# Will this change to a Trainium2 kernel pass its check?

The kernel runs 3 model parts in a row (ast, sdxl, stablelm) on the 8 cores of one Trainium2 chip. It is written with Tile and Bass and kept as a source tree under src/, which a build step joins into one file. The check builds it, runs it in the instruction-level simulator with the race detector on, and compares the outputs with a reference. The source before the change passes.

## The change

~~~diff
--- a/src/ast/plan.py
+++ b/src/ast/plan.py
@@ -36,7 +36,7 @@
         Buffer("a.xin", [SHARD, cfg.WIDTH], BF16, "setup", "setup"),
         Buffer("a.x", [SHARD, cfg.WIDTH], F32, "setup", "a1.sum"),
         Buffer("y0", [SHARD, cfg.WIDTH], BF16, "a1.sum", "a.publish"),
-        Buffer("y0.all", [SHARD, CORES - 1, cfg.WIDTH], BF16, "s.sum", "l.end"),
+        Buffer("y0.all", [SHARD, CORES - 1, cfg.WIDTH], BF16, "a.publish", "s.cross"),
         *(b for i in range(cfg.LAYERS) for b in layer(i)),
     ]
 
--- a/src/common/exchange.py
+++ b/src/common/exchange.py
@@ -16,10 +16,10 @@
                     count += group.remote_dma_broadcast_einops(dst, src, remote_sem=arrived, **{kind: pattern})
                 held = settle and i == len(waves) - 1
                 self.last = group.wait_inc(arrived, count, acquire=[dst for dst, _ in wave], block_collective=held)
-    def gather(self, pairs, settle=False):
-        self.send([[pair] for pair in pairs], "repeat", "R p f -> S p R f", settle)
-    def swap(self, waves):
-        self.send(waves, "rearrange", "R p S f -> S p R f")
+    def gather(self, pairs):
+        self.send([[pair] for pair in pairs], "repeat", "R p f -> S p R f")
+    def swap(self, waves, settle=False):
+        self.send(waves, "rearrange", "R p S f -> S p R f", settle)
     def among_four(self, waves):
         tc, targets = self.env.tc, [dst[:, 1:, :] for dst, _ in waves]
         self.sent += 1
@@ -41,10 +41,11 @@
         for arm in self.env.tc.SwitchCoreId([mybir.EngineType.SP]):
             if arm.logical % CORES == 0:
                 work(self.env.nc.sync)
-    def to_first(self, pairs):
+    def to_first(self, pairs, pause=0):
         tc, targets = self.env.tc, [dst for dst, _ in pairs]
         self.sent += 1
         with (
+            tc.manual_schedule(engines={mybir.EngineType.Pool}),
             tc.issue_after(self.last.ins),
             tc.collective(replica_groups=EVERYONE, shared_outs=targets, sems=len(pairs), stream=("first", self.sent)) as group,
         ):
@@ -55,7 +56,9 @@
                 first = CoreAddress.from_physical(chip[0])
                 if not rank:
                     group.wait_entry_barrier(synchronizes=[])
-                for arrived, (dst, src) in zip(group.sems, pairs):
+                for i, (arrived, (dst, src)) in enumerate(zip(group.sems, pairs)):
+                    if rank and i and pause:
+                        self.env.nc.gpsimd.nop(cycle_cnt=pause)
                     if rank:
                         group.remote_dma(dst[:, rank - 1, :], src, remote_sem=arrived, pid=first.pnc, routing_id=first.rid, dma_engine_mask=masks[rank])
                     else:
--- a/src/common/publish.py
+++ b/src/common/publish.py
@@ -1,6 +1,9 @@
 from src.common.shapes import SHARD
+CHUNKS, PAUSE = 8, 1800
 def rows(env, out, mine, others):
-    env.exchange.to_first([(others, mine)])
+    chunk = mine.shape[1] // CHUNKS
+    cuts = [slice(i * chunk, (i + 1) * chunk) for i in range(CHUNKS)]
+    env.exchange.to_first([(others[:, :, cut], mine[:, cut]) for cut in cuts], PAUSE)
     env.exchange.on_first(
         lambda queue: (
             queue.dma_start(out=out[:SHARD, :], in_=mine),
--- a/src/schedule.py
+++ b/src/schedule.py
@@ -1,8 +1,8 @@
 STAGES = (
     ["setup", "a0.norm", "a.vectors", "a0.qkv", "a0.attn", "s.vectors", "l.vectors", "a0.out", "a0.mnorm", "a0.up", "a0.down", "s.columns", "a0.sum"]
     + ["a1.norm", "s.memory", "a1.qkv", "a1.attn", "a1.out", "a1.mnorm", "a1.up", "a1.down", "a1.sum"]
-    + ["s.norm", "s.heads", "l.tables", "s.qkv", "s.attn", "s.out", "s.cross", "s.cout", "s.mnorm", "s.up", "s.down", "s.sum"]
-    + ["l.norm", "l.qkv", "l.attn", "a.publish", "s.publish", "l.out", "l.end"]
+    + ["s.norm", "s.heads", "l.tables", "s.qkv", "s.attn", "s.out", "a.publish", "s.cross", "s.cout", "s.mnorm", "s.up", "s.down", "s.sum"]
+    + ["l.norm", "s.publish", "l.qkv", "l.attn", "l.out", "l.end"]
 )
 FIRST, LAST = STAGES[0], STAGES[-1]
 NEXT_GO = ("s.wdown",)
--- a/src/sdxl/plan.py
+++ b/src/sdxl/plan.py
@@ -54,6 +54,6 @@
         Buffer("s.hid", [PART, cfg.HIDDEN, quad.TOKENS], BF16, "s.up", "s.up"),
         *shares.buffers("s", WAVES, "s.mnorm", "s.sum"),
         Buffer("y1", [SHARD, cfg.NEXT_WIDTH], BF16, "s.sum", "s.publish"),
-        Buffer("y1.all", [SHARD, CORES - 1, cfg.WIDTH], BF16, "s.sum", "l.end"),
+        Buffer("y1.all", [SHARD, CORES - 1, cfg.WIDTH], BF16, "s.sum", "l.attn"),
     ]
 
--- a/src/stablelm/attention.py
+++ b/src/stablelm/attention.py
@@ -16,7 +16,7 @@
 def share(env):
     y, width = env.tile("y1"), env.tile("s.x").shape[1]
     env.nc.vector.tensor_copy(y[:, width:], y[:, : cfg.WIDTH - width])
-    env.exchange.swap([[(env.tile("l.back")[:], y[:].rearrange("p (s c) -> p s c", s=CORES))]])
+    env.exchange.swap([[(env.tile("l.back")[:], y[:].rearrange("p (s c) -> p s c", s=CORES))]], settle=True)
 def attend(env, cols):
     mixed = [env.tile(f"l.m{j}") for j in range(BLOCKS)]
     outs = [mixed[i // 2][i % 2 * HEAD : (i % 2 + 1) * HEAD, :] for i in range(cfg.HEADS)]
@@ -28,7 +28,7 @@
         work.run([lambda i=i: heads.scores(i) for i in (0, 1)])
         heads.run()
 def send(env):
-    env.exchange.gather([(env.tile(f"l.mall{j}")[:], env.tile(f"l.m{j}")[:]) for j in range(BLOCKS)], settle=True)
+    env.exchange.gather([(env.tile(f"l.mall{j}")[:], env.tile(f"l.m{j}")[:]) for j in range(BLOCKS)])
 def out(env):
     weight, back, odd = env.tile("l.wo"), env.tile("l.back"), env.tile("l.odd")
     with Section(env, "l_out") as s:
~~~

## Review

The change touches the exchange, the publish step, stage order and buffer lifetimes. How does src/common/exchange.py send, hold and wait on semaphores before the change?

~~~text
$ cat -n src/common/exchange.py | sed -n '1,80p'
1	from concourse import bass, mybir
2	from concourse.libnrt import CoreAddress, get_dma_mask_from_physical, logical_to_physical_core_id
3	from src.common.shapes import CORES
4	EVERYONE = [list(range(CORES))]
5	PEERS = {1: 0x000F, 2: 0x03F0, 3: 0xFC00}
6	class Exchange:
7	    def __init__(self, env):
8	        self.env, self.last, self.sent = env, None, 0
9	    def send(self, waves, kind, pattern, settle=False):
10	        tc = self.env.tc
11	        targets = [dst for wave in waves for dst, _ in wave]
12	        with tc.collective(replica_groups=EVERYONE, shared_outs=targets, sems=len(waves)) as group:
13	            for i, (arrived, wave) in enumerate(zip(group.sems, waves)):
14	                count = 0
15	                for dst, src in wave:
16	                    count += group.remote_dma_broadcast_einops(dst, src, remote_sem=arrived, **{kind: pattern})
17	                held = settle and i == len(waves) - 1
18	                self.last = group.wait_inc(arrived, count, acquire=[dst for dst, _ in wave], block_collective=held)
19	    def gather(self, pairs, settle=False):
20	        self.send([[pair] for pair in pairs], "repeat", "R p f -> S p R f", settle)
21	    def swap(self, waves):
22	        self.send(waves, "rearrange", "R p S f -> S p R f")
23	    def among_four(self, waves):
24	        tc, targets = self.env.tc, [dst[:, 1:, :] for dst, _ in waves]
25	        self.sent += 1
26	        with tc.collective(replica_groups=EVERYONE, shared_outs=targets, sems=len(waves), stream=("four", self.sent)) as group:
27	            for arm in tc.SwitchCoreId([mybir.EngineType.Pool]):
28	                here = arm.logical - arm.logical % CORES
29	                for arrived, (dst, source) in zip(group.sems, waves):
30	                    transfers = []
31	                    for k, engines in PEERS.items():
32	                        there = logical_to_physical_core_id(here + (arm.logical % CORES ^ k), arm.node_id_4)
33	                        assert engines & get_dma_mask_from_physical(arm.pa.phys, there) == engines
34	                        core = CoreAddress.from_physical(there)
35	                        place = bass.Dst(dst[:, k, :], rid=core.rid, pnc=core.pnc, write_sem=arrived.sem)
36	                        transfers.append(bass.RemoteDMATransfer(dma_engine_mask=engines, src=source(k), dst=place))
37	                    group.remote_dma_fused(transfers)
38	            for arrived, target in zip(group.sems, targets):
39	                self.last = group.wait_inc(arrived, sum(engines.bit_count() for engines in PEERS.values()), acquire=[target])
40	    def on_first(self, work):
41	        for arm in self.env.tc.SwitchCoreId([mybir.EngineType.SP]):
42	            if arm.logical % CORES == 0:
43	                work(self.env.nc.sync)
44	    def to_first(self, pairs):
45	        tc, targets = self.env.tc, [dst for dst, _ in pairs]
46	        self.sent += 1
47	        with (
48	            tc.issue_after(self.last.ins),
49	            tc.collective(replica_groups=EVERYONE, shared_outs=targets, sems=len(pairs), stream=("first", self.sent)) as group,
50	        ):
51	            for arm in tc.SwitchCoreId([mybir.EngineType.Pool]):
52	                rank = arm.logical % CORES
53	                chip = [logical_to_physical_core_id(arm.logical - rank + r, arm.node_id_4) for r in range(CORES)]
54	                masks = [get_dma_mask_from_physical(core, chip[0]) for core in chip]
55	                first = CoreAddress.from_physical(chip[0])
56	                if not rank:
57	                    group.wait_entry_barrier(synchronizes=[])
58	                for arrived, (dst, src) in zip(group.sems, pairs):
59	                    if rank:
60	                        group.remote_dma(dst[:, rank - 1, :], src, remote_sem=arrived, pid=first.pnc, routing_id=first.rid, dma_engine_mask=masks[rank])
61	                    else:
62	                        group.wait_inc(arrived, sum(mask.bit_count() for mask in masks[1:]), acquire=[dst])
~~~

The file shows that to_first issues after self.last, that in it only core 0's arm calls wait_entry_barrier and wait_inc, and that settle passes block_collective on the last wave. Which lines in src use to_first, on_first, rows, swap, gather, among_four, publish, settle or self.last?

~~~text
$ grep -rnE 'to_first|on_first|rows\(|swap\(|gather\(|among_four|publish|settle|\.last\b|manual_schedule|issue_after|\.collective\(' src
src/sdxl/cross.py:35:def rows(env, half):
src/sdxl/cross.py:73:    rows(env, 0)
src/sdxl/cross.py:77:    rows(env, 1)
src/sdxl/layer.py:1:from src.common import publish
src/sdxl/layer.py:19:        "s.norm": lambda: (attention.gather(env), enter(env, env.tile("y0"))),
src/sdxl/layer.py:25:        "s.mnorm": lambda: mlp.gather(env),
src/sdxl/layer.py:29:        "s.publish": lambda: publish.rows(env, env.outs[1], env.tile("y1")[:, : cfg.WIDTH], env.tile("y1.all")[:]),
src/sdxl/mlp.py:14:def gather(env):
src/sdxl/plan.py:56:        Buffer("y1", [SHARD, cfg.NEXT_WIDTH], BF16, "s.sum", "s.publish"),
src/sdxl/memory.py:17:    env.exchange.gather([(keys, mine[:, :EACH]), (values, mine[:, EACH:])])
src/sdxl/attention.py:15:def gather(env):
src/sdxl/attention.py:52:    env.exchange.swap([places, [(middle[:], outs[4][:])]])
src/schedule.py:5:    + ["l.norm", "l.qkv", "l.attn", "a.publish", "s.publish", "l.out", "l.end"]
src/common/norm.py:14:        self.last = self.s.do("dve", self.env.nc.vector.bn_stats, out=self.slot(), in_=view, needs=needs)
src/common/norm.py:17:        self.last = self.s.do("dve", self.env.nc.vector.tensor_copy, self.slot(), src, needs=(self.last,))
src/common/norm.py:21:        both = s.do("dve", nc.vector.bn_aggr, out=self.work[: self.rows, MEAN : MEAN + 2], in_=stats, needs=(self.last,))
src/common/section.py:18:        self.last = {e: {} for e in ENGINES}
src/common/section.py:28:            for name, value in self.last[engine].items():
src/common/section.py:48:            self.last[engine][name] = self.count[engine]
src/common/publish.py:2:def rows(env, out, mine, others):
src/common/publish.py:3:    env.exchange.to_first([(others, mine)])
src/common/publish.py:4:    env.exchange.on_first(
src/common/arena.py:6:        self.first, self.last = first, last
src/common/arena.py:14:    spans = {b.name: (number[b.first], number[b.last]) for b in buffers}
src/common/shares.py:29:        self.env.exchange.among_four([(dst, lambda k, src=src: src[:, k, :]) for dst, src in pairs])
src/common/gathered.py:24:        self.env.exchange.gather([(dst[:].rearrange(flat[0]), src[:].rearrange(flat[1])) for dst, src in zip(self.every, self.sent)])
src/common/exchange.py:8:        self.env, self.last, self.sent = env, None, 0
src/common/exchange.py:9:    def send(self, waves, kind, pattern, settle=False):
src/common/exchange.py:12:        with tc.collective(replica_groups=EVERYONE, shared_outs=targets, sems=len(waves)) as group:
src/common/exchange.py:17:                held = settle and i == len(waves) - 1
src/common/exchange.py:18:                self.last = group.wait_inc(arrived, count, acquire=[dst for dst, _ in wave], block_collective=held)
src/common/exchange.py:19:    def gather(self, pairs, settle=False):
src/common/exchange.py:20:        self.send([[pair] for pair in pairs], "repeat", "R p f -> S p R f", settle)
src/common/exchange.py:21:    def swap(self, waves):
src/common/exchange.py:23:    def among_four(self, waves):
src/common/exchange.py:26:        with tc.collective(replica_groups=EVERYONE, shared_outs=targets, sems=len(waves), stream=("four", self.sent)) as group:
src/common/exchange.py:39:                self.last = group.wait_inc(arrived, sum(engines.bit_count() for engines in PEERS.values()), acquire=[target])
src/common/exchange.py:40:    def on_first(self, work):
src/common/exchange.py:44:    def to_first(self, pairs):
src/common/exchange.py:48:            tc.issue_after(self.last.ins),
(54 lines in all)
~~~

The grep showed rows called from src/sdxl/layer.py line 29 and to_first called in src/common/publish.py, with 14 further lines cut off. Buffers get spans from stage numbers in src/common/arena.py. How does the arena place buffers, and does it check overlaps of y0.all and y1.all with other live tiles?

~~~text
$ cat -n src/common/arena.py | sed -n '1,60p'
1	from src.common.shapes import F32
2	ALIGN = 64
3	class Buffer:
4	    def __init__(self, name, shape, dtype, first, last):
5	        self.name, self.shape, self.dtype = name, shape, dtype
6	        self.first, self.last = first, last
7	        size = 4 if dtype == F32 else 2
8	        for n in shape[1:]:
9	            size *= n
10	        self.bytes = -(-size // ALIGN) * ALIGN
11	        self.offset = None
12	def place(buffers, stages):
13	    number = {s: i for i, s in enumerate(stages)}
14	    spans = {b.name: (number[b.first], number[b.last]) for b in buffers}
15	    length = {name: hi - lo for name, (lo, hi) in spans.items()}
16	    orders = (
17	        lambda b: (-length[b.name], -b.bytes),
18	        lambda b: (-b.bytes, -length[b.name]),
19	        lambda b: -b.bytes * (length[b.name] + 1),
20	        lambda b: (length[b.name] < len(stages) // 2, -b.bytes),
21	        lambda b: (length[b.name] < len(stages) // 2, spans[b.name][0], -b.bytes),
22	        lambda b: (length[b.name] < len(stages) // 4, -b.bytes, spans[b.name][0]),
23	    )
24	    key = min(orders, key=lambda key: fit(sorted(buffers, key=key), spans))
25	    return fit(sorted(buffers, key=key), spans)
26	def fit(ordered, spans):
27	    done, top = [], 0
28	    for b in ordered:
29	        lo, hi = spans[b.name]
30	        busy = sorted((o.offset, o.offset + o.bytes) for o in done if spans[o.name][0] <= hi and lo <= spans[o.name][1])
31	        at = 0
32	        for start, end in busy:
33	            if at + b.bytes <= start:
34	                break
35	            at = max(at, end)
36	        b.offset = at
37	        done.append(b)
38	        top = max(top, at + b.bytes)
39	    return top
40	class Arena:
41	    def __init__(self, tc, stack, buffers, stages, limit):
42	        used = place(buffers, stages)
43	        assert used <= limit, f"SBUF plan takes {used} of {limit} bytes per partition"
44	        self.used, self.buffers, self.live = used, {b.name: b for b in buffers}, {}
45	        assert len(self.buffers) == len(buffers)
46	        self.by_tensor, self.turn = {}, dict.fromkeys(GROUPS, 0)
47	        self.pool = stack.enter_context(tc.sbuf_pool(name="arena", bufs=1))
48	        self.psum_pool = stack.enter_context(tc.psum_pool(name="banks", bufs=1))
49	    def known(self, tile):
50	        self.by_tensor[tile[:].tensor.name] = tile
51	        return tile
52	    def tile(self, name):
53	        if name not in self.live:
54	            b = self.buffers[name]
55	            self.live[name] = self.known(self.pool.tile(b.shape, b.dtype, name=name.replace(".", "_"), offset=b.offset))
56	        return self.live[name]
57	    def banks(self, first, shape, dtype=F32):
58	        return self.known(self.psum_pool.tile(shape, dtype, name=f"bank{first}", offset=first * BANK_BYTES))
59	    def psum(self, group, shape, dtype=F32):
60	        firsts = GROUPS[group]
~~~

src/common/arena.py places buffers first-fit with spans inclusive of both end stages, so two buffers with overlapping spans cannot share bytes. The change moves a.publish before s.cross and s.publish before l.qkv. What else does src/schedule.py set, such as the order of stages?

~~~text
$ cat -n src/schedule.py | sed -n '1,18p'
1	STAGES = (
2	    ["setup", "a0.norm", "a.vectors", "a0.qkv", "a0.attn", "s.vectors", "l.vectors", "a0.out", "a0.mnorm", "a0.up", "a0.down", "s.columns", "a0.sum"]
3	    + ["a1.norm", "s.memory", "a1.qkv", "a1.attn", "a1.out", "a1.mnorm", "a1.up", "a1.down", "a1.sum"]
4	    + ["s.norm", "s.heads", "l.tables", "s.qkv", "s.attn", "s.out", "s.cross", "s.cout", "s.mnorm", "s.up", "s.down", "s.sum"]
5	    + ["l.norm", "l.qkv", "l.attn", "a.publish", "s.publish", "l.out", "l.end"]
6	)
7	FIRST, LAST = STAGES[0], STAGES[-1]
8	NEXT_GO = ("s.wdown",)
9	def run(env, work, loads):
10	    assert set(work) == set(STAGES), set(work) ^ set(STAGES)
11	    for stage in STAGES:
12	        before = env.stream.signals
13	        with env.nc.named_scope(stage):
14	            work[stage]()
15	            for name, make in loads:
16	                if env.arena.buffers[name].first == stage:
17	                    behind = env.stream.signals if env.stream.signals > before else 0
18	                    env.stream.load(name.replace(".", "_"), make(), env.stream.signals + 1 if name in NEXT_GO else behind)
~~~

Hazards: slot counts once the ring comes round after an arm-only wait, new byte neighbours of y0.all and y1.all, Pool order with pauses, and the moved settle. What do docs say on manual_schedule and issue_after?

~~~text
$ grep -rnE 'manual_schedule|manual schedule|issue_after|block_collective|ring of|collective semaphores|remote_dma\b|nop\(' docs
(library or docs, not printed)
~~~

The docs hits pointed to 02-tile.md line 184 for manual_schedule and 556 for issue_after. What does the manual region promise and refuse, and can its Pool order cause a cycle with waits?

~~~text
$ cat -n docs/trainium-docs/programming-models/02-tile.md | sed -n '182,232p'
(library or docs, not printed)
~~~

The page says that, under the default scheduler, a manual region issues a listed engine's instructions in the written order with Tile's waits still added, and that the build ends in a deadlock report where the written order leaves an instruction waiting for a pool slot which nothing but a later one on its own engine gives back. The stage loop loads weights through env.stream with go numbers. How does src/common/stream.py order a weight load against earlier users of the bytes?

~~~text
$ cat -n src/common/stream.py | sed -n '1,18p'
1	RING = 8
2	class Stream:
3	    def __init__(self, env):
4	        self.env, self.turn, self.signals = env, 0, 0
5	        self.ring = [env.tc.alloc_semaphore(f"stream{i}") for i in range(RING)]
6	        self.go = env.tc.alloc_semaphore("stream_go")
7	    def signal(self):
8	        self.env.nc.tensor.sem_inc(self.go, 1)
9	        self.signals += 1
10	    def load(self, name, loads, behind):
11	        queue, arrived = self.env.nc.sync, self.ring[self.turn % RING]
12	        self.turn += 1
13	        tiles = {view.tensor.name: self.env.arena.by_tensor[view.tensor.name] for view, _ in loads}
14	        with self.env.tc.tile_critical(name="load_" + name, done={(arrived, 16 * len(loads)): [t[:] for t in tiles.values()]}):
15	            if behind:
16	                queue.wait_ge(self.go, behind)
17	            for view, source in loads:
18	                queue.dma_start(out=view, in_=source).then_inc(arrived, 16)
~~~

Stream loads sit on the sync queue with raw waits on stream_go, raised by PE, and s.wdown waits for a signal one ahead; publish DMAs use that same queue. Which sdxl buffers begin or end around s.out, s.cross and l.norm, and could they neighbour y0.all or y1.all?

~~~text
$ cat -n src/sdxl/plan.py | sed -n '1,58p'
1	from src.common import columns, gathered, quad, shares
2	from src.common.arena import Buffer
3	from src.common.heads import HALF
4	from src.common.shapes import BF16, CORES, F32, HEAD, PART, SHARD
5	from src.sdxl import config as cfg
6	COLUMNS = 6 * cfg.COLS + 2 * cfg.HIDDEN
7	WAVES = (4, 3, 2, 1)
8	def memory():
9	    each = cfg.WIDTH // CORES
10	    return [
11	        Buffer("s.wckv", [PART, cfg.MEM_COLS, 2 * each], BF16, "a0.up", "s.memory"),
12	        Buffer("s.memr", [PART, cfg.MEM_COLS * PART], BF16, "a0.up", "s.memory"),
13	        Buffer("s.mem", [PART, cfg.MEM_COLS, PART], BF16, "s.memory", "s.memory"),
14	        Buffer("s.kv", [PART, 2 * each], BF16, "s.memory", "a1.qkv"),
15	        Buffer("s.keys", [PART, CORES, each], BF16, "a0.up", "s.heads"),
16	        Buffer("s.values", [PART, CORES, each], BF16, "a0.up", "s.heads"),
17	        Buffer("s.ck", [HEAD + 1, 2, cfg.COLS, cfg.MEM], BF16, "s.heads", "s.cross"),
18	        Buffer("s.cv", [PART, 2 * cfg.COLS, HEAD + 1], BF16, "s.heads", "s.cross"),
19	    ]
20	def cross():
21	    pairs = cfg.WIDTH // PART
22	    return [
23	        Buffer("s.wcq", [PART, cfg.COLS, cfg.WIDTH], BF16, "s.qkv", "s.cross"),
24	        Buffer("s.wco", [PART, cfg.COLS, cfg.WIDTH], BF16, "s.out", "s.cout"),
25	        Buffer("s.cn", [SHARD, cfg.WIDTH], BF16, "s.out", "s.cross"),
26	        Buffer("s.ch", [PART, cfg.COLS, SHARD], BF16, "s.out", "s.cross"),
27	        Buffer("s.cq", [HEAD + 1, 2, pairs, SHARD], BF16, "s.cross", "s.cross"),
28	        Buffer("s.cneg", [SHARD, 2 * pairs], BF16, "s.cross", "s.cross"),
29	        Buffer("s.cp", [PART, 2, pairs, SHARD], BF16, "s.cross", "s.cross"),
30	        Buffer("s.crinv", [SHARD, 2 * pairs], F32, "s.cross", "s.cross"),
31	        Buffer("s.cmix", [SHARD, 2 * pairs, HEAD], BF16, "s.cross", "s.cross"),
32	        *(Buffer(f"s.cm{h}", [PART, cfg.COLS // 2, SHARD], BF16, "s.cross", "s.cout") for h in (0, 1)),
33	    ]
34	def buffers():
35	    return [
36	        *columns.buffers("s", COLUMNS, "s.vectors", "s.columns", "s.sum"),
37	        *(Buffer(f"s.{n}", [1, cfg.WIDTH], BF16, "s.vectors", "s.sum") for n in ("bo", "bco", "bdown")),
38	        *memory(),
39	        *cross(),
40	        Buffer("s.x", [SHARD, cfg.WIDTH], F32, "s.norm", "s.sum"),
41	        Buffer("s.wqkv", [PART, cfg.COLS, 3 * cfg.MINE], BF16, "a1.up", "s.qkv"),
42	        Buffer("s.wof", [PART, CORES, cfg.WIDTH], BF16, "s.qkv", "s.out"),
43	        Buffer("s.wos", [HEAD, CORES // 2, cfg.WIDTH], BF16, "s.qkv", "s.out"),
44	        *(Buffer(f"s.wgate{h}", [PART, cfg.COLS, cfg.HIDDEN // 2 * PART], BF16, stage, "s.up") for h, stage in enumerate(("s.out", "s.cross"))),
45	        *(Buffer(f"s.wup{h}", [PART, cfg.COLS, cfg.HIDDEN // 2 * PART], BF16, stage, "s.up") for h, stage in enumerate(("s.out", "s.cross"))),
46	        Buffer("s.wdown", [PART, cfg.HIDDEN, cfg.WIDTH], BF16, "s.mnorm", "s.up"),
47	        Buffer("s.n1", [SHARD, cfg.WIDTH], BF16, "a1.sum", "s.norm"),
48	        *gathered.buffers("s.1", cfg.COLS, cfg.GATHER_WAVES, SHARD, "a1.sum", "s.qkv", "a1.mnorm"),
49	        *(Buffer(f"s.mu{u}", [HEAD, CORES, HALF], BF16, "s.qkv", "s.out") for u in range(2 * cfg.WHOLE + 1)),
50	        Buffer("s.mf", [PART, CORES, 2, HALF], BF16, "s.attn", "s.out"),
51	        Buffer("s.ms", [HEAD, CORES, HALF], BF16, "s.attn", "s.out"),
52	        Buffer("s.n2", [SHARD, cfg.WIDTH], BF16, "s.cout", "s.mnorm"),
53	        *quad.buffers("s.2", cfg.COLS, cfg.GATHER_WAVES, "s.cout", "s.up", "s.cross"),
54	        Buffer("s.hid", [PART, cfg.HIDDEN, quad.TOKENS], BF16, "s.up", "s.up"),
55	        *shares.buffers("s", WAVES, "s.mnorm", "s.sum"),
56	        Buffer("y1", [SHARD, cfg.NEXT_WIDTH], BF16, "s.sum", "s.publish"),
57	        Buffer("y1.all", [SHARD, CORES - 1, cfg.WIDTH], BF16, "s.sum", "l.end"),
58	    ]
~~~

The plan shows s.wdown starts at s.mnorm and that s.n2 starts at s.cout, the stage after y0.all now ends. Hazard: publish DMA behind the s.wdown wait on sync. Where are stream signals raised, and which code uses transposes, sync DMAs or manual ordering?

~~~text
$ grep -rnE '\.signal\(\)|signals|nc\.sync|transpose|tile_critical|add_manual_dep|high_priority|dma_start|EngineType\.|WIDTH\b.*= [0-9]|CHUNK' src
src/sdxl/cross.py:67:        nc.tensor.transpose(turned[:, j, :], flat[:, at : at + PART], env.tile("ident")[:SHARD, :SHARD])
src/sdxl/config.py:3:WIDTH = 1280
src/sdxl/config.py:4:NEXT_WIDTH = 2048
src/sdxl/memory.py:10:            nc.tensor.transpose(turned[:, j, :], raw[:, (first + j) * PART : (first + j + 1) * PART], env.tile("ident")[:])
src/sdxl/memory.py:26:            nc.tensor.transpose(turned[:, j, :], flat[:, (first + j) * PART : (first + j + 1) * PART], env.tile("ident")[:])
src/sdxl/weights.py:39:        env.stream.load("s_vectors", self.loads + rows, env.stream.signals)
src/schedule.py:12:        before = env.stream.signals
src/schedule.py:17:                    behind = env.stream.signals if env.stream.signals > before else 0
src/schedule.py:18:                    env.stream.load(name.replace(".", "_"), make(), env.stream.signals + 1 if name in NEXT_GO else behind)
src/common/section.py:22:        self.body = self.env.tc.tile_critical(name=self.name, done=self.done)
src/common/publish.py:6:            queue.dma_start(out=out[:SHARD, :], in_=mine),
src/common/publish.py:7:            queue.dma_start(out=out[SHARD:, :].rearrange("(r p) c -> p r c", p=SHARD), in_=others),
src/common/stream.py:4:        self.env, self.turn, self.signals = env, 0, 0
src/common/stream.py:9:        self.signals += 1
src/common/stream.py:11:        queue, arrived = self.env.nc.sync, self.ring[self.turn % RING]
src/common/stream.py:14:        with self.env.tc.tile_critical(name="load_" + name, done={(arrived, 16 * len(loads)): [t[:] for t in tiles.values()]}):
src/common/stream.py:18:                queue.dma_start(out=view, in_=source).then_inc(arrived, 16)
src/common/rows.py:19:                env.stream.signal()
src/common/consts.py:19:    nc.sync.dma_start(out=raw[:], in_=table[:, :])
src/common/columns.py:21:            queue.dma_start(out=place, in_=view)
src/common/columns.py:26:        nc.tensor.transpose(turned[:], env.tile(f"{self.tag}.rows")[: self.count, :], env.tile("ident")[: self.count, : self.count])
src/common/exchange.py:27:            for arm in tc.SwitchCoreId([mybir.EngineType.Pool]):
src/common/exchange.py:41:        for arm in self.env.tc.SwitchCoreId([mybir.EngineType.SP]):
src/common/exchange.py:43:                work(self.env.nc.sync)
src/common/exchange.py:51:            for arm in tc.SwitchCoreId([mybir.EngineType.Pool]):
src/ast/config.py:4:WIDTH = 768
src/ast/layer.py:22:    env.nc.sync.dma_start(out=env.tile("a.xin")[:], in_=env.ins["ast_x"][:, :])
src/ast/weights.py:31:        self.first.start(self.env.nc.sync)
src/stablelm/config.py:2:WIDTH = 2048
src/stablelm/attention.py:53:            queue.dma_start(out=out[:, : cfg.MINE], in_=mine)
src/stablelm/attention.py:54:            queue.dma_start(out=out[:, cfg.MINE :].rearrange("p (r c) -> p r c", c=cfg.MINE), in_=others)
src/stablelm/weights.py:18:        env.stream.load("l_vectors", self.loads + rotary.sources(env), env.stream.signals)
src/stablelm/rotary.py:43:            nc.tensor.transpose(columns[:LOW, at : at + size], angles[:size, i, b, :], env.tile("ident")[:size, :size])
~~~

The grep showed that signal is called in src/common/rows.py line 19, transposes are on nc.tensor, and the widths 768 and 1280 divide by 8 into 96 and 160. y0 and y1 now end earlier, at the moved publish stages. Where in src are y0, y1, their all tiles, l.back, share, attend, send and out used?

~~~text
$ grep -rnE '"y[01]|l\.back|l\.mall|share\(|attention\.|l\.norm|"l\.(qkv|attn|out|end)"|settle' src
src/sdxl/layer.py:12:    return attention.follow(env, cols, (env.tile("a.x")[:], env.tile("y0")[:]))
src/sdxl/layer.py:19:        "s.norm": lambda: (attention.gather(env), enter(env, env.tile("y0"))),
src/sdxl/layer.py:20:        "s.qkv": lambda: attention.attend(env),
src/sdxl/layer.py:21:        "s.attn": lambda: attention.send(env),
src/sdxl/layer.py:22:        "s.out": lambda: attention.out(env, cols),
src/sdxl/layer.py:29:        "s.publish": lambda: publish.rows(env, env.outs[1], env.tile("y1")[:, : cfg.WIDTH], env.tile("y1.all")[:]),
src/sdxl/plan.py:56:        Buffer("y1", [SHARD, cfg.NEXT_WIDTH], BF16, "s.sum", "s.publish"),
src/sdxl/plan.py:57:        Buffer("y1.all", [SHARD, CORES - 1, cfg.WIDTH], BF16, "s.sum", "l.end"),
src/schedule.py:5:    + ["l.norm", "l.qkv", "l.attn", "a.publish", "s.publish", "l.out", "l.end"]
src/common/exchange.py:9:    def send(self, waves, kind, pattern, settle=False):
src/common/exchange.py:17:                held = settle and i == len(waves) - 1
src/common/exchange.py:19:    def gather(self, pairs, settle=False):
src/common/exchange.py:20:        self.send([[pair] for pair in pairs], "repeat", "R p f -> S p R f", settle)
src/ast/layer.py:11:        "a.publish": lambda: publish.rows(env, env.outs[0], env.tile("y0")[:], env.tile("y0.all")[:]),
src/ast/layer.py:12:        "a0.sum": lambda: mlp.add(env, 0, attention.follow(env, 1, cols)),
src/ast/layer.py:16:        for name, stage in (("qkv", attention.attend), ("out", attention.out), ("up", mlp.forward)):
src/ast/layer.py:18:        for name, stage in (("norm", attention.gather), ("attn", attention.send), ("mnorm", mlp.gather), ("down", mlp.send)):
src/ast/layer.py:25:    attention.first(env, cols)
src/ast/plan.py:38:        Buffer("y0", [SHARD, cfg.WIDTH], BF16, "a1.sum", "a.publish"),
src/ast/plan.py:39:        Buffer("y0.all", [SHARD, CORES - 1, cfg.WIDTH], BF16, "s.sum", "l.end"),
src/stablelm/layer.py:5:    return attention.follow(env, cols, (env.tile("s.x")[:], env.tile("y1")[:, : env.tile("s.x").shape[1]]))
src/stablelm/layer.py:10:        "l.norm": lambda: (attention.gather(env), attention.share(env)),
src/stablelm/layer.py:11:        "l.qkv": lambda: attention.attend(env, cols),
src/stablelm/layer.py:12:        "l.attn": lambda: attention.send(env),
src/stablelm/layer.py:13:        "l.out": lambda: attention.out(env),
src/stablelm/layer.py:14:        "l.end": lambda: attention.end(env),
src/stablelm/plan.py:17:        Buffer("l.rotate", [PART, PART], BF16, "l.tables", "l.qkv"),
src/stablelm/plan.py:18:        Buffer("l.mask", [PART, 2, PART], BF16, "l.tables", "l.qkv"),
src/stablelm/plan.py:20:        Buffer("l.odd", [SHARD, WINDOW + PART], BF16, "l.tables", "l.out"),
src/stablelm/plan.py:21:        Buffer("l.cos", [PART, cfg.TOKENS], BF16, "l.tables", "l.qkv"),
src/stablelm/plan.py:22:        Buffer("l.sin", [PART, cfg.TOKENS], BF16, "l.tables", "l.qkv"),
src/stablelm/plan.py:26:        *columns.buffers("l", COLUMNS, "l.vectors", "l.tables", "l.qkv"),
src/stablelm/plan.py:28:        Buffer("l.n", [SHARD, cfg.WIDTH], BF16, "s.sum", "l.norm"),
src/stablelm/plan.py:29:        *gathered.buffers("l", cfg.COLS, cfg.GATHER_WAVES, cfg.SENT, "s.sum", "l.qkv", "s.down"),
src/stablelm/plan.py:30:        Buffer("l.back", [SHARD, CORES, cfg.MINE], BF16, "s.sum", "l.out"),
src/stablelm/plan.py:31:        Buffer("l.wqkv", [PART, cfg.COLS, 3 * cfg.MINE], BF16, "s.up", "l.qkv"),
src/stablelm/plan.py:32:        Buffer("l.wo", [PART, cfg.COLS, cfg.MINE], BF16, "s.up", "l.out"),
src/stablelm/plan.py:33:        *(Buffer(f"l.flat{i}", [PART, cfg.TOKENS], BF16, "l.qkv", "l.qkv") for i in range(4)),
src/stablelm/plan.py:34:        *(Buffer(f"l.{n}{i}", [PART, cfg.TOKENS], BF16, "l.qkv", "l.qkv") for i in range(4) for n in ("straight", "crossed")),
src/stablelm/plan.py:35:        Buffer("l.qbias", [PART, 2], F32, "l.tables", "l.qkv"),
(50 lines in all)
~~~

Those lines show share called in l.norm, before the moved s.publish (the diff shows that it reads y1), and y0 passed to enter in s.norm; no line shown reads either tile after its new end. The lines of src/stablelm/attention.py were cut off. How many semaphores may the collective ring hold, and how do eight slots per publish, instead of one, fit?

~~~text
$ grep -rnE 'COLLECTIVE_(SEM|SLOT|RING)|collective_slots|collective_sem|num_collective|MAX_COLLECTIVE|max_collective' lib/concourse
(library or docs, not printed)
~~~

The grep showed a default of eight ring slots, stub line 484, so eight chunks likely take the whole ring, and it pointed to a check in tile_slot_turns.py at 134 and 220 to 274. What must hold of counts and other cores before a slot is taken again, and what is refused?

~~~text
$ cat -n lib/concourse/tile_slot_turns.py | sed -n '200,279p'
(library or docs, not printed)
~~~

After those lines, the arm-only wait before reuse looks likely to be allowed. The placement sum at s.cross and the order of s.wdown against the publish DMAs on sync were not resolved. Does the changed kernel pass the check?

## Verdict

1. The change sends each publish in eight column chunks with Pool pauses, moves a.publish before s.cross and s.publish before l.qkv, shortens y0.all and y1.all, and moves settle to the swap in l.norm.
2. Chunks: 768 / 8 = 96 and 1280 / 8 = 160 columns leave no tail; each chunk has its own slot, and core 0 acquires each slice (exchange.py 58-62).
3. Counts: the ring defaults to eight slots (tile_rust.pyi 484), so eight chunks likely take all of it. Reuse after the arm-only wait is likely allowed.
4. Bytes: arena.py 30 separates inclusive spans. share reads y1 in l.norm, before s.publish; y0 is read in s.norm, before a.publish. Reuse of y0.all after s.cross likely waits for the publish DMA.
5. Pool: under the default scheduler the manual region keeps the written order, with Tile's waits still added; no later instruction was seen that an earlier one in it needs.
6. Open, and heaviest: the raw s.wdown wait on sync (stream.py 16) could run ahead of the publish DMAs, and a tile on y0.all's bytes could then block PE. Also open: the SBUF sum at s.cross. Both are judged less likely than a pass.

Forecast: passes.

## The check

~~~text
tile_stack_ast_sdxl_stablelm.py: 47 modules, 1870 lines
Relative error of output 0 in the simulator: 3.856e-03
Relative error of output 1 in the simulator: 4.675e-03
Relative error of output 2 in the simulator: 4.691e-03
1 passed
~~~

## What the pass rests on

The check passed with errors of 3.856e-03 to 4.691e-03, but that does not settle why. The safety likely rests most on the acquire of each of the eight chunks ahead of the publish DMA on core 0. What are the exact lines of to_first in the changed src/common/exchange.py?

~~~text
$ cat -n src/common/exchange.py | sed -n '40,66p'
40	    def on_first(self, work):
41	        for arm in self.env.tc.SwitchCoreId([mybir.EngineType.SP]):
42	            if arm.logical % CORES == 0:
43	                work(self.env.nc.sync)
44	    def to_first(self, pairs, pause=0):
45	        tc, targets = self.env.tc, [dst for dst, _ in pairs]
46	        self.sent += 1
47	        with (
48	            tc.manual_schedule(engines={mybir.EngineType.Pool}),
49	            tc.issue_after(self.last.ins),
50	            tc.collective(replica_groups=EVERYONE, shared_outs=targets, sems=len(pairs), stream=("first", self.sent)) as group,
51	        ):
52	            for arm in tc.SwitchCoreId([mybir.EngineType.Pool]):
53	                rank = arm.logical % CORES
54	                chip = [logical_to_physical_core_id(arm.logical - rank + r, arm.node_id_4) for r in range(CORES)]
55	                masks = [get_dma_mask_from_physical(core, chip[0]) for core in chip]
56	                first = CoreAddress.from_physical(chip[0])
57	                if not rank:
58	                    group.wait_entry_barrier(synchronizes=[])
59	                for i, (arrived, (dst, src)) in enumerate(zip(group.sems, pairs)):
60	                    if rank and i and pause:
61	                        self.env.nc.gpsimd.nop(cycle_cnt=pause)
62	                    if rank:
63	                        group.remote_dma(dst[:, rank - 1, :], src, remote_sem=arrived, pid=first.pnc, routing_id=first.rid, dma_engine_mask=masks[rank])
64	                    else:
65	                        group.wait_inc(arrived, sum(mask.bit_count() for mask in masks[1:]), acquire=[dst])
~~~

The result gave line 65, where core 0 acquires each chunk of y0.all or y1.all on its own slot; the publish DMA reads all chunks at once. Does the kernel fail once chunks 1 to 7 are acquired for later writes instead of reads, with sends, counts and slots left as they are?

Line 65 of src/common/exchange.py makes later reads on core 0 wait for each chunk's arrivals, so the publish DMA over y0.all or y1.all follows all eight. With acquire_for_writing for chunks 1 to 7, reads wait for chunk 0 at most, while the senders pause 1800 cycles before each later chunk. The sync queue should then read columns that no peer has written yet, so the check should report a bad read on core 0, or else the race detector a data race on the late remote writes.

~~~diff
--- a/src/common/exchange.py
+++ b/src/common/exchange.py
@@ -62,5 +62,5 @@
                     if rank:
                         group.remote_dma(dst[:, rank - 1, :], src, remote_sem=arrived, pid=first.pnc, routing_id=first.rid, dma_engine_mask=masks[rank])
                     else:
-                        group.wait_inc(arrived, sum(mask.bit_count() for mask in masks[1:]), acquire=[dst])
+                        group.wait_inc(arrived, sum(mask.bit_count() for mask in masks[1:]), **{"acquire_for_writing" if i else "acquire": [dst]})
 
~~~

The build should succeed, and the run should stop on core 0 at the publish DMA of y0.all, likely with a bad read of bytes that are unwritten or last written through another tensor; a data race is second likeliest.

~~~text
tile_stack_ast_sdxl_stablelm.py: 47 modules, 1870 lines
E   concourse.bass_interp.WorkerRaceCondition: Worker process crashed during simulation: 1 (exit code 1)
E   Worker 1 raised bass_rust.RaceCondition: Multi-core race on y0_all_8612: prior op issued by core 1, current op issued by core 0 (detected on core 0)
E   READ(y0_all_8612) without proper synchronization with prior op WRITE(y0_all_8612) that updates collective_0_88 to 96, but this READ only waited on collective_0_88 >= 80. The current op is SDMA packets on HWDGE queue of SP (qSPDynamicHW) engines 0,1,2,3,4,5,6,7,8,9,10,11,12,13,14,15 (#74 on engine 0).
E   Prior Instruction I-8690 :  PL RemoteDMAHostgenTriggerAnt out=[dt.bfloat16@y0_all_8612_set+96:[[5376, 96], [1, 96]]] in=[dt.bfloat16@y0_7766_set+96:[[768, 96], [1, 96]]] local_sem_update=SyncUpdate(sync_type='semaphore', id=129, ant_name='DMAHOSTGEN1_88', update_mode='sem-add-imm', update_value=16, update_reg=None) dma_engine_masks=[65535] alu_ops=[0] n_srcs=[1] n_dsts=[1] dst_core_ids=[4] dst_routing_ids=[0] dst_write_sems=[118] dst_write_sem_names=['collective_0_88'] src_core_ids=[256] src_read_sems=[256] src_read_sem_names=['']  layer=timed_kernel/a.publish
E   Current Instruction I-15918 :  SP DMACopy wait:S[DMAHOSTGEN0_88]>=192 out=[dt.bfloat16@out_0_set+73728:[[768, 96], [73728, 7], [1, 768]]] in=[dt.bfloat16@y0_all_8612_set:[[5376, 96], [768, 7], [1, 768]]] queue=qSPDynamicHW mode=Copy oob_is_err=True cce_op=AluOpType.bypass single_packet=False ant_dge_precooked=True  update:S[DMAHW5_88]+=16 layer=timed_kernel/a.publish
E   Prior WRITE AP: PhysicalAccessPattern(ap=[[5376, 96], [1, 96]], offset=96, dtype=dt.bfloat16, dynamic_ap_info=None, memref='y0_all_8612', memsetref='y0_all_8612_set', shape_register=None, bass_ap=None)
E   Current READ AP: PhysicalAccessPattern(ap=[[5376, 96], [768, 7], [1, 768]], offset=0, dtype=dt.bfloat16, dynamic_ap_info=None, memref='y0_all_8612', memsetref='y0_all_8612_set', shape_register=None, bass_ap=None)
E   Shadow view of prior WRITE:1769
E   Shadow view of current READ:1823
E   Prior Instruction Traceback:
E     File "test_sim_stack_ast_sdxl_stablelm.py", line 1161, in test_tile_stack_ast_sdxl_stablelm
E       _rtest()
E     File "test_sim_stack_ast_sdxl_stablelm.py", line 867, in test_tile_stack_ast_sdxl_stablelm
E       _ret = tile_stack_ast_sdxl_stablelm_kernel(tc, ins, outs)
E     File "src/main.py:47, in tile_stack_ast_sdxl_stablelm_kernel
E       schedule__run(env, work, [*ast_layer__loads(env), *sdxl_layer__loads(env), *stablelm_layer__loads(env)])
E     File "src/schedule.py:14, in schedule__run
E       work[stage]()
E     File "src/ast/layer.py:11, in <lambda>
E       "a.publish": lambda: common_publish__rows(env, env.outs[0], env.tile("y0")[:], env.tile("y0.all")[:]),
E     File "src/common/publish.py:6, in common_publish__rows
E       env.exchange.to_first([(others[:, :, cut], mine[:, cut]) for cut in cuts], common_publish__PAUSE)
E     File "src/common/exchange.py:63, in to_first
E       group.remote_dma(dst[:, rank - 1, :], src, remote_sem=arrived, pid=first.pnc, routing_id=first.rid, dma_engine_mask=masks[rank])
E     File "concourse/tile.py", line 1128, in remote_dma
E   Current Instruction Traceback:
E     File "test_sim_stack_ast_sdxl_stablelm.py", line 1161, in test_tile_stack_ast_sdxl_stablelm
E       _rtest()
E     File "test_sim_stack_ast_sdxl_stablelm.py", line 867, in test_tile_stack_ast_sdxl_stablelm
E       _ret = tile_stack_ast_sdxl_stablelm_kernel(tc, ins, outs)
E     File "src/main.py:47, in tile_stack_ast_sdxl_stablelm_kernel
E       schedule__run(env, work, [*ast_layer__loads(env), *sdxl_layer__loads(env), *stablelm_layer__loads(env)])
E     File "src/schedule.py:14, in schedule__run
E       work[stage]()
E     File "src/ast/layer.py:11, in <lambda>
E       "a.publish": lambda: common_publish__rows(env, env.outs[0], env.tile("y0")[:], env.tile("y0.all")[:]),
E     File "src/common/publish.py:7, in common_publish__rows
E       env.exchange.on_first(
E     File "src/common/exchange.py:43, in on_first
E       work(self.env.nc.sync)
E     File "src/common/publish.py:10, in <lambda>
E       queue.dma_start(out=out[common_shapes__SHARD:, :].rearrange("(r p) c -> p r c", p=common_shapes__SHARD), in_=others),
E   caused by RuntimeError: in instruction I-15918: OpDebugInfo(OpDebugInfoData { op_name: None, tensorizer_id: None, filename: Some("tile_stack_ast_sdxl_stablelm.py"), lineno: Some(1075), bass_funcname: Some("common_publish__rows.<locals>.<lambda>"), kernel_name: Some("test_tile_stack_ast_sdxl_stablelm:timed_kernel/a.publish"), 
1 failed
~~~

## Why

In to_first of src/common/exchange.py, core 0 announces each chunk's arrivals with acquire=[dst]; the second sync-queue DMA of rows in src/common/publish.py then reads all of y0.all or y1.all. With every chunk after the first put under acquire_for_writing, the run stopped in a.publish with a RaceCondition: of collective_0_88 the DMA's read of y0.all had waited only for 80, while core 1's write at column 96 updates it to 96. That run does not reach a verdict on y1.all, and none isolates the moved stages, shorter spans, moved settle or s.wdown order.

The try slipped in ranking a bad read of unwritten columns first; the report was a data race, with core 1's write as the prior op.

In these runs the publishes held where the whole receiving tile, in one part or eight, was named in acquire=, and a.publish raced where seven of eight parts were named in acquire_for_writing= instead.

Read before the verdict: src/common/exchange.py:1-80, src/common/arena.py:1-60, src/schedule.py:1-18, docs/trainium-docs/programming-models/02-tile.md:182-232, src/common/stream.py:1-18, src/sdxl/plan.py:1-58, lib/concourse/tile_slot_turns.py:200-279.
